# Will this change to a Trainium2 kernel pass its check?

The kernel runs 3 model parts in a row (glmedge, zamba, falcon3) on the 8 cores of one Trainium2 chip. It is written with Tile and Bass and kept as a source tree under src/, which a build step joins into one file. The check builds it, runs it in the instruction-level simulator with the race detector on, and compares the outputs with a reference. The source before the change passes.

## The change

~~~diff
--- a/src/common/stream.py
+++ b/src/common/stream.py
@@ -1,4 +1,4 @@
-RUN = 128
+RUN = 512
 class Stream:
     DEPTH = 16
     def __init__(self, k):
--- a/src/schedule.py
+++ b/src/schedule.py
@@ -32,9 +32,9 @@
     t = k.t
     k.sp_id, k.pool_id = k.sp.partition_id(), k.pool.partition_id()
     issue = k.stream.issue
-    issue("constants", load.constants(k), k.act, run=2048)
-    issue("loads1", [*load.block(k, 0), *load.attention(k, 0), *load.block(k, 1), *load.block(k, 2), *load.attention(k, 1)], run=2048)
-    issue("loads2", [*load.out(k), *load.residual(k), *load.ffn(k, "gate", 0), *load.ffn(k, "up", 0)], run=2048)
+    issue("constants", load.constants(k), k.act)
+    issue("loads1", [*load.block(k, 0), *load.attention(k, 0), *load.block(k, 1), *load.block(k, 2), *load.attention(k, 1)])
+    issue("loads2", [*load.out(k), *load.residual(k), *load2.constants(k), *load.ffn(k, "gate", 0), *load.ffn(k, "up", 0)])
     consts.build(k)
     qkv.double(k)
     for b in BLOCKS:
@@ -87,9 +87,10 @@
         do(project.product, 2)
         do(ffn.up, 0, 0)
         do(project.pack, 2)
+        do(taps.spread)
     x.gather(t("x1g2")[:], t("pay2")[:])
     issue("loads3", [k.stream.hold("pay0"), *load.ffn(k, "gate", 1), *load.ffn(k, "up", 1), *load.down(k)])
-    issue("loads4", [*load2.constants(k), *load2.first(k), *load2.gate(k)])
+    issue("loads4", [*load2.first(k), *load2.gate(k)])
     with section(k, "ffn01") as do:
         do(ffn.stats, 1)
         do(ffn.gate, 1, 0)
@@ -184,7 +185,7 @@
     for b in (1, 2):
         x.rows(0, b, t(f"res2{b}")[:])
     setup3.zeros(k)
-    issue("loads7", load3.values(k), run=256)
+    issue("loads7", load3.values(k))
     with section(k, "products3") as do:
         do(scan.mix, 1, 0)
         do(scan.fades, 1, 1)
@@ -203,7 +204,7 @@
         do(qkv3.fold)
     x.to_pair(t("q3g")[:], t("q3s")[:])
     x.rows(1, 0, t("res30")[:])
-    issue("loads8", [*load3.keys(k, 2), *load3.keys(k, 3)], run=256)
+    issue("loads8", [*load3.keys(k, 2), *load3.keys(k, 3)])
     with section(k, "scan2") as do:
         do(scan.mix, 2, 0)
         do(scan.fades, 2, 1)
--- a/src/zamba/load.py
+++ b/src/zamba/load.py
@@ -3,9 +3,9 @@
 from src.zamba import config as c
 def constants(k):
     t, i, pid = k.t, k.ins, k.sp_id
-    taps, rw = t("taps"), t("rows")
+    taps, rw = t("taps4"), t("rows")
     for first, base, offset, n in ((0, 0, pid * 512, 512), (512, 4096, pid // 2 * 64, 64), (576, 4352, pid // 2 * 64, 64)):
-        yield "taps", taps[:, :, first : first + n], i["zamba_taps"][:, bass.ds(offset + base, n)].partition_broadcast(128)
+        yield "taps4", taps[:, first : first + n], i["zamba_taps"][:, bass.ds(offset + base, n)]
     for j, name in enumerate(("dt_bias", "a_log", "skip")):
         yield "rows", rw[:, j, :], i[f"zamba_{name}"][:].partition_broadcast(128)
 def first(k):
--- a/src/zamba/plan.py
+++ b/src/zamba/plan.py
@@ -9,6 +9,7 @@
         a.place(f"wo2{n}", m.W_O2 + n * 4096, [P, c.OCH, 512])
     o = m.CONST + 3328
     a.place("taps", o, [P, c.TAPS, c.WIDE])
+    a.place("taps4", m.W_D + 16384, [c.TAPS, c.WIDE])
     a.place("rows", o + 5120, [P, 3, 8])
     a.place("dtb", o + 5184, [P, 8], F32)
     a.place("decay", o + 5216, [P, 8], F32)
--- a/src/zamba/taps.py
+++ b/src/zamba/taps.py
@@ -1,5 +1,14 @@
 from src.common.types import ACTF, ALU, P
 from src.zamba import config as c
+def spread(k):
+    for j in range(c.TAPS):
+        row = k.t("ident")[0 : c.TAPS, j : j + 1].broadcast_to([c.TAPS, P])
+        for first, n, lane in ((0, c.VAL, k.act), (c.VAL, 128, k.dve)):
+            bank, cols = k.mm.hold(k.pe), slice(first, first + n)
+            full = k.pe.tick(k.pe.matmul(bank.f32[:, 0:n], lhsT=row, rhs=k.t("taps4")[:, cols], start=True, stop=True))
+            lane.wait(full)
+            copy = lane.copy if lane is k.act else lane.tensor_copy
+            bank.free(lane.tick(copy(k.t("taps")[:, j, cols], bank.f32[:, 0:n])))
 def weigh(k, b):
     now, u, out, last = k.now, k.t(f"u{b % 2}"), k.t(f"tapped{b % 2}"), k.t("tapped")
     ready = [*now.get(f"u{b % 2} narrow"), *now.get(f"u{b % 2} wide")]
~~~

## Review

The diff raises RUN in src/common/stream.py from 128 to 512 and drops run= arguments from several issue calls. This look at that file asks how RUN, DEPTH and hold decide the queue, the waits and the semaphore counts of each load.

~~~text
$ cat -n src/common/stream.py | sed -n '1,60p'
1	RUN = 128
2	class Stream:
3	    DEPTH = 16
4	    def __init__(self, k):
5	        self.k, self.turn = k, 0
6	        self.sems = [k.tc.alloc_semaphore(f"load{i}") for i in range(self.DEPTH)]
7	    def issue(self, name, loads, lane=None, run=RUN):
8	        k, done, landed, held = self.k, {}, {}, []
9	        queue = lane.eng if lane else k.sp
10	        with k.nc.allow_non_contiguous_dma(reason="columns of weights and small constants"):
11	            with k.tc.tile_critical(name=name, done=done):
12	                for tensor, place, source in loads:
13	                    if source is None:
14	                        queue.clobber_nop([queue.lower_ap(place)])
15	                        held.append(k.arena[tensor][:])
16	                        continue
17	                    sem = self.sems[self.turn % self.DEPTH]
18	                    self.turn += 1
19	                    count = landed.get(id(sem), 0)
20	                    if count:
21	                        queue.wait_ge(sem, count)
22	                    for to, of in pieces(place, source, run):
23	                        queue.dma_start(out=to, in_=of).then_inc(sem, 16)
24	                        count += 16
25	                    landed[id(sem)] = count
26	                    done.setdefault((sem, count), []).extend([k.arena[tensor][:], *held])
27	                    held = []
28	    def hold(self, tensor):
29	        place = self.k.arena[tensor][:]
30	        return tensor, place, None
31	def pieces(place, source, run):
32	    width = place.shape[-1]
33	    for first in range(0, width, run):
34	        at = (slice(None),) * (len(place.shape) - 1) + (slice(first, min(first + run, width)),)
35	        yield place[at], source[at]
~~~

RUN only sets the piece width per dma_start; one semaphore of 16 serves each load, with a wait_ge on its reuse inside one issue. The diff places taps4 at m.W_D + 16384: which lines of src place tiles from W_D?

~~~text
$ grep -rnE 'W_D\b|CONST\b|taps4|"taps"|W_O2\b' src
src/schedule.py:26:    consts.place(k, m.CONST)
src/common/plan.py:1:W_QKV, W_O1, W_G, W_U, W_D, W_U1, W_U2 = 0, 16384, 24576, 49152, 73728, 98304, 114688
src/common/plan.py:2:W_Z2, W_O2, W_3, KT = W_QKV, W_G, W_G + 16384, W_G + 32768
src/common/plan.py:3:CACHE_V, CACHE_K, W_O3 = W_U1, W_O1, W_D + 16384
src/common/plan.py:4:G_3 = W_D
src/common/plan.py:5:CONST = 119296
src/common/plan.py:6:A1 = CONST + 12288
src/zamba/plan.py:9:        a.place(f"wo2{n}", m.W_O2 + n * 4096, [P, c.OCH, 512])
src/zamba/plan.py:10:    o = m.CONST + 3328
src/zamba/plan.py:11:    a.place("taps", o, [P, c.TAPS, c.WIDE])
src/zamba/taps.py:10:        marks.append(lane.tick(lane.tensor_tensor(dst, u[:], k.t("taps")[:, j, :], ALU.mult)))
src/zamba/load.py:6:    taps, rw = t("taps"), t("rows")
src/zamba/load.py:8:        yield "taps", taps[:, :, first : first + n], i["zamba_taps"][:, bass.ds(offset + base, n)].partition_broadcast(128)
src/glmedge/plan.py:6:    for i, at in enumerate((m.A2, m.A2 + 4096, m.W_D)):
src/glmedge/plan.py:13:        a.place(f"wd{n}", m.W_D + n * 6144, [P, c.FCH, 512])
~~~

The grep showed src/common/plan.py setting W_D to 73728 and W_O3 to W_D + 16384, the very offset of taps4, while src/glmedge/plan.py:6 and :13 place tiles from W_D. What shapes and names do the tiles there have, and do any reach taps4?

~~~text
$ cat -n src/glmedge/plan.py | sed -n '1,60p'
1	from src.common import plan as m
2	from src.common.types import F32, P
3	from src.glmedge import config as c
4	def place(a):
5	    a.place("wo1", m.W_O1, [P, c.CHUNKS, c.SLICE])
6	    for i, at in enumerate((m.A2, m.A2 + 4096, m.W_D)):
7	        a.place(f"hT{i}", at, [P, c.CHUNKS, P])
8	    for i in range(2):
9	        a.place(f"wqkv{i}", m.W_QKV + i * 8192, [P, c.CHUNKS // 2, c.QKV])
10	        a.place(f"wg{i}", m.W_G + i * 12288, [P, c.CHUNKS, 384])
11	        a.place(f"wu{i}", m.W_U + i * 12288, [P, c.CHUNKS, 384])
12	    for n in range(4):
13	        a.place(f"wd{n}", m.W_D + n * 6144, [P, c.FCH, 512])
14	    for b in range(c.BLOCKS):
15	        a.place(f"in{b}", m.W_U1 + b * 4096, [P, c.D])
16	        a.place(f"recv{b}", m.A1 + b * 4352, [P, 8, 272])
17	        a.place(f"mixg{b}", m.A3 + b * 4096, [P, 8, 2, P])
18	        a.place(f"x1g{b}", m.A4 + b * 4352, [P, 8, 272])
19	        a.place(f"mixs{b}", m.A8 + b * 512, [P, 2, P])
20	        a.place(f"pay{b}", m.A8 + 1536 + b * 544, [P, 272])
21	    for i in range(2):
22	        a.place(f"part{i}", m.A2 + i * 4352, [P, 8, 272])
23	        a.place(f"sil{i}", m.A6 + i * 768, [P, 384])
24	        a.place(f"hid{i}", m.A6 + 1536 + i * 1536, [P, c.FF])
25	        a.place(f"hidT{i}", m.A6 + 4608 + i * 1536, [P, c.FCH, P])
26	    o = m.A5
27	    a.place("qkT", o, [P, 3, 3, P])
28	    a.place("v1", o + 2304, [P, 3, P])
29	    a.place("qkb0", o + 3072, [P, 3, P])
30	    a.place("qkb1", m.W_U1 + 13056, [P, 3, P])
31	    a.place("rot0", m.W_U1 + 12288, [P, 3, 64], F32)
32	    a.place("rot1", o + 3840, [P, 3, 64], F32)
33	    a.place("rot2", o + 4608, [P, 3, 32, 2], F32)
34	    for i, at in enumerate((o + 5376, m.A6)):
35	        a.place(f"prob{i}", at, [P, 2, 384], F32)
36	        a.place(f"probn{i}", at + 3072, [P, 2, 384])
37	        a.place(f"probT{i}", at + 4608, [P, 2, 3, P])
38	    a.place("x_sl", m.A7, [P, 3, c.SLICE])
39	    for b in range(c.BLOCKS):
40	        a.place(f"res1{b}", m.A7 + 1536 + b * 1024, [P, c.SLICE], F32)
41	        a.place(f"res2{b}", m.A7 + 4608 + b * 512, [P, c.SLICE])
42	    s = m.A8 + 3168
43	    for i, name in enumerate([f"r{n}{b}" for n in range(1, 5) for b in range(3)] + ["soft0", "soft1", "ss4", "r5", "soft3"]):
44	        a.place(name, s + 32 * i, [P, 8], F32)
45	    a.place("gains", s + 544, [P, 32], F32)
46	    for i in range(2):
47	        a.place(f"xb{i}", s + 672 + i * 512, [P, c.SLICE])
48	    a.place("tree", m.CACHE_K, [P, 4, 256], F32)
49	    a.place("graw", s + 2720, [32, P])
50	    a.place("cos1", s + 2976, [P, 3, 32])
51	    a.place("sin1", s + 3168, [P, 3, 32])
52	    a.place("cos2", m.A9 + 1024, [P, 3, 64])
53	    a.place("junk", m.A9, [P, 512])
54	    a.place("wide", m.A4 + 8704, [P, c.D])
~~~

Those lines place wd2 at 73728 + 2 x 6144 = 86016, with 6144-byte strides, so wd2 shares 90112 onward with taps4. Open hazards: wd2 overwriting taps4, spread reading before its load, bank or semaphore counts. In src/schedule.py, what stands around spread and loads3?

~~~text
$ cat -n src/schedule.py | sed -n '1,80p'
1	from src.common import consts
2	from src.common import plan as m
3	from src.common.exchange import Exchange
4	from src.common.lanes import section
5	from src.common.types import BF
6	from src.falcon3 import attend as attend3
7	from src.falcon3 import hand, keys
8	from src.falcon3 import load as load3
9	from src.falcon3 import out as out3
10	from src.falcon3 import plan as plan3
11	from src.falcon3 import qkv as qkv3
12	from src.falcon3 import setup as setup3
13	from src.glmedge import attend, down, enter, ffn, load, project, qkv
14	from src.glmedge import plan as plan1
15	from src.zamba import gate, inproj, scan, setup, steps, taps
16	from src.zamba import load as load2
17	from src.zamba import plan as plan2
18	BLOCKS = range(3)
19	def run(k):
20	    place(k)
21	    with k.tc.manual_schedule():
22	        start(k)
23	        layer1(k)
24	        layer2(k)
25	def place(k):
26	    consts.place(k, m.CONST)
27	    plan1.place(k.arena)
28	    plan2.place(k.arena)
29	    plan3.place(k.arena)
30	    k.y = [[k.nc.dram_tensor(f"y{layer}_{b}", [128, 8, 256], BF)[:] for b in BLOCKS] for layer in range(2)]
31	def start(k):
32	    t = k.t
33	    k.sp_id, k.pool_id = k.sp.partition_id(), k.pool.partition_id()
34	    issue = k.stream.issue
35	    issue("constants", load.constants(k), k.act, run=2048)
36	    issue("loads1", [*load.block(k, 0), *load.attention(k, 0), *load.block(k, 1), *load.block(k, 2), *load.attention(k, 1)], run=2048)
37	    issue("loads2", [*load.out(k), *load.residual(k), *load.ffn(k, "gate", 0), *load.ffn(k, "up", 0)], run=2048)
38	    consts.build(k)
39	    qkv.double(k)
40	    for b in BLOCKS:
41	        k.pool.memset(t(f"pay{b}")[:], 0.0)
42	    buffers = [t(f"{name}{b}")[:] for name in ("mixg", "x1g", "recv") for b in BLOCKS] + [t(n)[:] for n in ("h3g", "q3g", "m3g", "y3g", "land")]
43	    k.exchange = Exchange(k, buffers + k.y[0] + k.y[1], 25)
44	def layer1(k):
45	    t, x, issue = k.t, k.exchange, k.stream.issue
46	    with section(k, "attention") as do:
47	        do(consts.columns, 26)
48	        for b in BLOCKS:
49	            do(enter.columns, b)
50	            do(enter.stats, b)
51	            do(qkv.products, b, 0)
52	        do(qkv.products, 0, 1)
53	        do(qkv.split, 0)
54	        do(qkv.products, 1, 1)
55	        do(qkv.columns, 0)
56	        do(attend.scores, 0)
57	        do(attend.weigh, 0)
58	        do(qkv.split, 1)
59	        do(qkv.products, 2, 1)
60	        do(attend.turn, 0)
61	        do(attend.mix, 0)
62	        do(qkv.columns, 1)
63	        do(attend.scores, 1)
64	        do(qkv.split, 2)
65	        do(attend.weigh, 1)
66	        do(qkv.columns, 2)
67	        do(attend.turn, 1)
68	        do(attend.scores, 2)
69	        do(attend.mix, 1)
70	        do(attend.weigh, 2)
71	    x.columns(0)
72	    x.columns(1)
73	    with section(k, "project0") as do:
74	        do(project.product, 0)
75	        do(attend.turn, 2)
76	        do(attend.mix, 2)
77	        do(project.pack, 0)
78	    x.gather(t("x1g0")[:], t("pay0")[:])
79	    x.columns(2)
80	    with section(k, "project1") as do:
~~~

The plan lines show wd2 over taps4; the loader's own order and its guard are still open. This grep follows the names tick, hold, wait and free from the spread function in the diff, and section from src/schedule.py: where in src are they defined?

~~~text
$ grep -rnE 'def (section|tick|hold|wait|free|place|copy|now|load|down|spread|double|build)\b|class |ident\b|tile_critical' src
src/schedule.py:25:def place(k):
src/common/partial.py:30:        mm = k.pe.matmul(bank.f32[:, 0:256], lhsT=k.t("ident")[:], rhs=received[:, r, 0:256], start=r == 0, stop=r == 7)
src/common/ctx.py:4:class Ctx:
src/common/arena.py:5:class Arena:
src/common/arena.py:11:    def place(self, name, offset, shape, dtype=BF):
src/common/arena.py:22:class Bank:
src/common/arena.py:29:    def free(self, *marks):
src/common/arena.py:32:class Ring:
src/common/arena.py:35:    def hold(self, lane):
src/common/stream.py:2:class Stream:
src/common/stream.py:11:            with k.tc.tile_critical(name=name, done=done):
src/common/stream.py:28:    def hold(self, tensor):
src/common/lanes.py:2:class Lane:
src/common/lanes.py:10:    def tick(self, inst):
src/common/lanes.py:14:    def wait(self, *marks):
src/common/lanes.py:19:class Section:
src/common/lanes.py:39:def section(k, name):
src/common/lanes.py:43:    with k.tc.tile_critical(name=name, done=done):
src/common/consts.py:6:def place(k, offset):
src/common/consts.py:8:    for name in ("ident", "upper", "ones", "cbias", "fbias", "shift0", "shift1", "shift2", "back0", "back1", "back2"):
src/common/consts.py:16:def build(k):
src/common/consts.py:18:    select(k, t("ident")[:], 0, -1, 1, ALU.is_equal, 0.0, 1.0)
src/common/consts.py:35:    full = k.pe.tick(k.pe.transpose(bank.bf[:, 0:rows], k.t("graw")[0:rows, :], k.t("ident")[0:rows, 0:rows]))
src/common/exchange.py:4:class Exchange:
src/common/payload.py:7:        turned = k.pe.transpose(bank.bf[:, j * P : (j + 1) * P], src[:, j * P : (j + 1) * P], k.t("ident")[:])
src/build.py:43:class Module:
src/build.py:112:            self.edit(n.lineno, line.index(n.name.encode(), line.index(b"class " if isinstance(n, ast.ClassDef) else b"def ", n.col_offset) + 4), n.name, self.prefix + n.name)
src/build.py:158:def load(name):
src/build.py:181:    def place(name):
src/zamba/plan.py:4:def place(a):
src/zamba/steps.py:43:    full = k.pe.tick(k.pe.transpose(bank.bf[0:72, 0:P], k.t("rsp")[:], k.t("ident")[:]))
src/zamba/taps.py:16:    shifts = [(t(f"shift{j}"), tapped[:, j, :]) for j in range(3)] + [(t("ident"), t("tapped")[:])]
src/zamba/taps.py:36:        flip = k.pe.transpose(bank.bf[0:64, i * P : (i + 1) * P], k.t("pg")[:, 64 * i : 64 * i + 64], k.t("ident")[:])
src/zamba/scan.py:17:            mm = k.pe.matmul(heads, lhsT=t("ident")[:], rhs=later, start=False, stop=True)
src/glmedge/plan.py:4:def place(a):
src/glmedge/enter.py:14:            flip = k.pe.transpose(bank.bf[:, i * P : (i + 1) * P], x[:, ch * P : (ch + 1) * P], k.t("ident")[:])
src/glmedge/ffn.py:35:        flip = k.pe.transpose(bank.bf[:, i * P : (i + 1) * P], hid[:, first : first + P], k.t("ident")[:])
src/glmedge/attend.py:12:        full = k.pe.tick(k.pe.matmul(s[:, b * P : n], lhsT=t("ident")[:], rhs=t("cbias")[:], start=False, stop=True))
src/glmedge/attend.py:40:            last = k.pe.transpose(flip[:, h, r, :], probn[:, h, r * P : (r + 1) * P], k.t("ident")[:])
src/glmedge/load.py:27:def down(k):
(50 lines in all)
~~~

The lines showed start and layer1 up to line 80 only, so the neighbours of spread stay open, and the list put Lane, Section and section in src/common/lanes.py. What do tick, wait and the section's done list record, and does a section wait for earlier loads?

~~~text
$ cat -n src/common/lanes.py | sed -n '1,60p'
1	from contextlib import contextmanager
2	class Lane:
3	    def __init__(self, tc, eng, name):
4	        self.eng, self.sem = eng, tc.alloc_semaphore(name)
5	        self.start()
6	    def __getattr__(self, name):
7	        return getattr(self.eng, name)
8	    def start(self):
9	        self.count, self.seen = 0, {}
10	    def tick(self, inst):
11	        inst.then_inc(self.sem, 1)
12	        self.count += 1
13	        return self, self.count
14	    def wait(self, *marks):
15	        for lane, count in filter(None, marks):
16	            if self.seen.get(id(lane), 0) < count:
17	                self.eng.wait_ge(lane.sem, count)
18	                self.seen[id(lane)] = count
19	class Section:
20	    def __init__(self, k):
21	        self.k, self.used, self.ends, self.spans, self.marks = k, {}, {}, {}, {}
22	        self.stage = set()
23	    def post(self, name, *marks):
24	        self.marks[name] = marks
25	    def get(self, name):
26	        return self.marks.get(name, ())
27	    def do(self, stage, *args):
28	        before, self.stage = [lane.count for lane in self.k.lanes], set()
29	        stage(self.k, *args)
30	        for name in self.stage:
31	            span = self.spans.setdefault(name, {})
32	            span.update((i, lane.count) for i, lane in enumerate(self.k.lanes) if lane.count > before[i])
33	    def ends_of(self, name):
34	        if name in self.ends:
35	            return self.ends[name]
36	        span = self.spans.get(name) or {i: lane.count for i, lane in enumerate(self.k.lanes) if lane.count}
37	        return [(self.k.lanes[i], count) for i, count in span.items()]
38	@contextmanager
39	def section(k, name):
40	    for lane in k.lanes:
41	        lane.start()
42	    done, k.now = {}, Section(k)
43	    with k.tc.tile_critical(name=name, done=done):
44	        yield k.now.do
45	        for lane in k.lanes:
46	            if lane.count:
47	                done[lane.sem, lane.count] = []
48	        for tensor, whole in k.now.used.items():
49	            for lane, count in k.now.ends_of(tensor):
50	                done.setdefault((lane.sem, count), []).append(whole)
51	    k.now = None
~~~

Each section restarts the lane counts and hands the last count of a tensor's stages to done, so taps4 closes at spread's counts. Whether such marks make loads3 wait is open. How does src/common/arena.py make overlapping tiles, and how does hold order bank reuse?

~~~text
$ cat -n src/common/arena.py | sed -n '1,60p'
1	from concourse import mybir
2	from src.common.types import BF, F32, P
3	KB = 1024
4	BASE, SIZE = 16512, 212_800
5	class Arena:
6	    def __init__(self, nc, stack):
7	        self.nc, self.tensors, self.spans = nc, {}, {}
8	        left = nc._sbuf_addr_for_side("left")
9	        stack.enter_context(nc.sbuf_tensor("arena", [P, BASE - left + SIZE], mybir.dt.uint8))
10	        self.banks = [nc.alloc_psum_tensor(f"bank{i}", [P, 512], F32) for i in range(8)]
11	    def place(self, name, offset, shape, dtype=BF):
12	        size = 4 if dtype == F32 else 2
13	        for n in shape[1:]:
14	            size *= n
15	        assert offset % 32 == 0 and offset + size <= SIZE, (name, offset, size)
16	        assert name not in self.tensors, name
17	        self.spans[name] = (offset, offset + size)
18	        self.tensors[name] = self.nc.alloc_sbuf_tensor_at(name, list(shape), dtype, offset=BASE + offset)
19	        return self.tensors[name]
20	    def __getitem__(self, name):
21	        return self.tensors[name]
22	class Bank:
23	    def __init__(self, k, name, handle):
24	        self.k, self.name, self.handle = k, name, handle
25	        self.f32, self.bf = handle[:], handle[:].bitcast(BF)
26	    def resume(self):
27	        self.k.now.used.setdefault(self.name, self.handle[:])
28	        return self
29	    def free(self, *marks):
30	        self.k.last(self.name, *marks)
31	        self.k.held.discard(self.name)
32	class Ring:
33	    def __init__(self, k, banks):
34	        self.k, self.banks, self.turn = k, banks, 0
35	    def hold(self, lane):
36	        for _ in self.banks:
37	            handle = self.banks[self.turn % len(self.banks)]
38	            self.turn += 1
39	            if handle.name not in self.k.held:
40	                break
41	        else:
42	            raise AssertionError("every bank of the ring is held")
43	        name = handle.name
44	        self.k.held.add(name)
45	        self.k.now.used[name] = handle[:]
46	        lane.wait(*self.k.now.ends.get(name, ()))
47	        return Bank(self.k, name, handle)
~~~

The ring skips held banks, raises an error when each is held, and makes the lane wait for the marks of the last free in the same section. Arena keeps byte spans; how they are used was not shown. What do Ctx.t, last and mm in src/common/ctx.py do with tiles, marks and banks?

~~~text
$ cat -n src/common/ctx.py | sed -n '1,60p'
1	from src.common.arena import Arena, Ring
2	from src.common.lanes import Lane
3	from src.common.stream import Stream
4	class Ctx:
5	    def __init__(self, tc, ins, outs, stack):
6	        nc = tc.nc
7	        self.tc, self.nc, self.ins, self.outs, self.stack = tc, nc, ins, outs, stack
8	        engines = (nc.tensor, nc.scalar, nc.vector, nc.gpsimd)
9	        self.lanes = [Lane(tc, eng, name) for eng, name in zip(engines, ("pe", "act", "dve", "pool"))]
10	        self.pe, self.act, self.dve, self.pool = self.lanes
11	        self.sp, self.now, self.held, self.qkv, self.acc = nc.sync, None, set(), {}, None
12	        self.arena = Arena(nc, stack)
13	        self.stream = Stream(self)
14	        self.mm = Ring(self, self.arena.banks[0:4])
15	        self.tr = Ring(self, self.arena.banks[4:6])
16	        self.sm = Ring(self, self.arena.banks[6:8])
17	    def t(self, name):
18	        if self.now:
19	            self.now.used[name] = self.arena[name][:]
20	            self.now.stage.add(name)
21	        return self.arena[name]
22	    def last(self, name, *marks):
23	        self.now.ends[name] = marks
~~~

Ctx.t records each tile in the section's used list and stage, and mm holds banks 0 to 3, but the byte spans' use was not shown. Overlap of taps4 and wd2 rests on tile_critical: what do the docs say it waits for, and how does done release tiles?

~~~text
$ grep -rnE 'tile_critical|clobber_nop|manual_schedule|overlap.*(tensor|address|byte)|done=' docs
(library or docs, not printed)
~~~

The grep in docs/trainium-docs/programming-models/02-tile.md pointed to lines 140 to 180: done= values start from zero at the section's entry, and tensors that alloc_sbuf_tensor_at gives common bytes but differing names count as aliases at body edges. Whether a load body with done waits for aliased readers is open: what do lines 137 to 176 say?

~~~text
$ cat -n docs/trainium-docs/programming-models/02-tile.md | sed -n '137,180p'
(library or docs, not printed)
~~~

The page says that with done= Tile holds an access in the body back for earlier work on that tensor, that at a body's edges it orders tensors which alloc_sbuf_tensor_at gives common bytes but differing names as aliases, and that listed counts start at entry. Arena.place calls alloc_sbuf_tensor_at under separate names, which covers wd2 after taps4. Open: held mm banks at spread, and early rows and taps bytes. Which lines hold or free mm banks or place constants by offset?

~~~text
$ grep -rnE 'mm\.hold|bank\.free|\.resume\(|\boffset \+|offset \+=|arena\.place|acc\b.*(hold|free)|"rows"|broadcast_to|def (constants|up|gate|product|spread)\(' src
src/common/partial.py:2:def product(k, name, xT, weight, chunks, quarters, *marks):
src/common/partial.py:5:        bank = k.mm.hold(k.pe)
src/common/partial.py:15:        bank.free(ends[-1])
src/common/partial.py:28:    bank = k.mm.hold(k.pe)
src/common/arena.py:15:        assert offset % 32 == 0 and offset + size <= SIZE, (name, offset, size)
src/common/arena.py:17:        self.spans[name] = (offset, offset + size)
src/common/consts.py:10:        offset += 256
src/common/consts.py:12:    a.place("sel", offset + 96, [72, 8])
src/common/consts.py:13:    a.place("nsel", offset + 128, [72, 8])
src/common/consts.py:14:    a.place("mhalf", offset + 160, [P, 8], F32)
src/common/consts.py:15:    return offset + 192
src/common/consts.py:38:    bank.free(ready)
src/common/payload.py:10:    wide = gains.unsqueeze(2).broadcast_to([P, n, P])
src/common/payload.py:12:    bank.free(ready)
src/zamba/inproj.py:7:def product(k, b, name, n):
src/zamba/inproj.py:8:    x, w, bank = k.t(f"x1g{b}"), k.t(name), k.mm.hold(k.pe)
src/zamba/inproj.py:24:    bank.free(ready)
src/zamba/inproj.py:31:    bank.free(ready)
src/zamba/inproj.py:33:def gate(k, b):
src/zamba/inproj.py:38:    bank.free(ready)
src/zamba/setup.py:3:    t, rows = k.t, k.t("rows")
src/zamba/gate.py:7:    summed = k.dve.tick(k.dve.tensor_tensor(m, k.acc.resume().f32, t("vskip")[:], ALU.add))
src/zamba/gate.py:8:    k.acc.free(summed)
src/zamba/gate.py:27:        stat = k.dve.tick(k.dve.tensor_copy(t(name)[:, :, 256:258].bitcast(F32), t("ss4")[:, 0:1].unsqueeze(1).broadcast_to([P, 8, 1])))
src/zamba/gate.py:39:    bank.free(ready)
src/zamba/plan.py:12:    a.place("rows", o + 5120, [P, 3, 8])
src/zamba/steps.py:38:    bank.free(run)
src/zamba/steps.py:47:    bank.free(ready)
src/zamba/steps.py:52:    wide = lambda a: a.unsqueeze(2).broadcast_to([P, 8, 64])
src/zamba/taps.py:21:        bank = k.mm.hold(k.pe)
src/zamba/taps.py:28:        bank.free(ready)
src/zamba/taps.py:41:    bank.free(ready)
src/zamba/load.py:4:def constants(k):
src/zamba/load.py:6:    taps, rw = t("taps"), t("rows")
src/zamba/load.py:8:        yield "taps", taps[:, :, first : first + n], i["zamba_taps"][:, bass.ds(offset + base, n)].partition_broadcast(128)
src/zamba/load.py:10:        yield "rows", rw[:, j, :], i[f"zamba_{name}"][:].partition_broadcast(128)
src/zamba/load.py:18:def gate(k):
src/zamba/scan.py:12:            pick = lambda name: t(name)[:, 4 * q + h : 4 * q + h + 1].broadcast_to([72, P])
src/zamba/scan.py:16:            later = t("fbias")[:].unsqueeze(1).broadcast_to([P, 4, P])
src/zamba/scan.py:21:        bank.free(ready)
(86 lines in all)
~~~

The lines put consts' last bytes at most 11 x 256 + 192 = 3008 past CONST, below taps at 3328, so early rows and taps miss them. Whether mm is wholly held at spread was not shown. Which functions hold mm banks across stages, and what is VAL, the split width in spread?

~~~text
$ grep -rnE 'k\.mm\.hold|^[A-Z0-9_, ]*\bVAL\b|def (up|gate|product|products|pack)\(|partial\.product|k\.acc\b|k\.qkv\b|held\b' src
src/common/partial.py:2:def product(k, name, xT, weight, chunks, quarters, *marks):
src/common/partial.py:5:        bank = k.mm.hold(k.pe)
src/common/partial.py:28:    bank = k.mm.hold(k.pe)
src/common/ctx.py:11:        self.sp, self.now, self.held, self.qkv, self.acc = nc.sync, None, set(), {}, None
src/common/arena.py:31:        self.k.held.discard(self.name)
src/common/arena.py:39:            if handle.name not in self.k.held:
src/common/arena.py:42:            raise AssertionError("every bank of the ring is held")
src/common/arena.py:44:        self.k.held.add(name)
src/common/stream.py:8:        k, done, landed, held = self.k, {}, {}, []
src/common/stream.py:15:                        held.append(k.arena[tensor][:])
src/common/stream.py:26:                    done.setdefault((sem, count), []).extend([k.arena[tensor][:], *held])
src/common/stream.py:27:                    held = []
src/zamba/config.py:4:VAL = HEADS * HE
src/zamba/inproj.py:7:def product(k, b, name, n):
src/zamba/inproj.py:8:    x, w, bank = k.t(f"x1g{b}"), k.t(name), k.mm.hold(k.pe)
src/zamba/inproj.py:33:def gate(k, b):
src/zamba/gate.py:7:    summed = k.dve.tick(k.dve.tensor_tensor(m, k.acc.resume().f32, t("vskip")[:], ALU.add))
src/zamba/gate.py:8:    k.acc.free(summed)
src/zamba/gate.py:23:    full, ends = partial.product(k, name, t("mT"), "wo2", c.OCH, quarters, *now.get("mT"))
src/zamba/taps.py:21:        bank = k.mm.hold(k.pe)
src/zamba/load.py:18:def gate(k):
src/zamba/scan.py:39:    k.acc = k.mm.hold(k.pe) if r == 0 else k.acc.resume()
src/zamba/scan.py:42:        out = k.acc.f32[:, h * 64 : (h + 1) * 64]
src/glmedge/down.py:4:def product(k, b, *quarters):
src/glmedge/down.py:7:    full, ends = partial.product(k, f"part{i}", k.t(f"hidT{i}"), "wd", c.FCH, quarters, *ready)
src/glmedge/down.py:18:def pack(k, b):
src/glmedge/project.py:4:def product(k, b):
src/glmedge/project.py:5:    t, mix, bank = k.t, k.t(f"mixg{b}"), k.mm.hold(k.pe)
src/glmedge/project.py:15:def pack(k, b):
src/glmedge/ffn.py:7:def gate(k, b, n):
src/glmedge/ffn.py:13:def up(k, b, n):
src/glmedge/ffn.py:22:def product(k, b, name):
src/glmedge/ffn.py:23:    x, w, bank = k.t(f"x1g{b}"), k.t(name), k.mm.hold(k.pe)
src/glmedge/attend.py:7:    banks = [k.mm.hold(k.pe), k.mm.hold(k.pe)] if b == 2 else [k.sm.hold(k.pe)] * 2
src/glmedge/attend.py:48:    t, bank, i = k.t, k.mm.hold(k.pe), b % 2
src/glmedge/qkv.py:3:def products(k, b, h):
src/glmedge/qkv.py:6:        k.qkv[b] = k.mm.hold(k.pe)
src/glmedge/qkv.py:9:        mm = k.pe.matmul(k.qkv[b].f32, lhsT=hT[:, 8 * h + ch, :], rhs=w[:, ch, :], start=h == ch == 0, stop=h == 1 and ch == 7)
src/glmedge/qkv.py:14:    t, bank, full = k.t, k.qkv[b], k.now.get(f"qkv{b}")[0]
src/falcon3/attend.py:15:    t, bank = k.t, k.mm.hold(k.pe)
(46 lines in all)
~~~

The list showed that project and ffn products hold one mm bank each and attend two at block 2, and that config sets VAL to HEADS * HE without its number. Their frees were not shown, so full holding at spread and VAL's size stay open. What does the check return?

## Verdict

1. The change stages tap rows in taps4, spreads them by PE through mm banks into taps during the third project section, moves the tap and row loads into loads2, and makes 512 columns the load piece width.
2. taps4 starts at 73728 + 16384 = 90112; wd2 (glmedge/plan.py:13) spans 86016 to 92160, so loads3 overwrites it. Before, taps had its own bytes. Now, by the Tile page (lines 153-154), an access in a done= body waits for earlier work on its tensor, and at the body's edges also on an alias: a tensor that alloc_sbuf_tensor_at gave common bytes and a differing name, as Arena.place does for taps4 and wd2. Ctx.t lists taps4, and lanes.py:48-50 gives it the counts at spread's end. Closed; loads3 stands later, so no cycle shows.
3. spread before its load: loads2 precedes it, and stream.py:26 lists taps4 at the full count. Closed.
4. Counts: pieces add 16 each, reuse waits for the whole count (stream.py:19-25), and Tile counts the semaphores listed in done= from the section's entry. Closed.
5. Early rows and taps: consts.py ends by CONST + 3008, below taps at CONST + 3328. The other CONST placements are those in zamba/plan.py. Closed for these tiles.
6. Banks: arena.py:29-47 makes PE wait for the copy that freed a bank. A ring wholly held would raise an error; frees in ffn and project were not read. Open, likely harmless.
7. VAL was seen as HEADS * HE, likely 512, which with 128 covers the 640 columns. Open, likely harmless. The one-hot row likely copies each tap exactly.
8. The wd2 overlap weighs most and is ordered, so the kernel likely passes.

Forecast: passes.

## The check

~~~text
tile_stack_glmedge_zamba_falcon3.py: 41 modules, 1551 lines
Relative error of output 0 in the simulator: 4.263e-03
Relative error of output 1 in the simulator: 6.478e-03
Relative error of output 2 in the simulator: 7.307e-03
1 passed
~~~

## What the pass rests on

The check passed with relative errors of 4.263e-03 to 7.307e-03, so the spread result and the bank supply held in that run. The overlap of wd2 with taps4 relies on spread standing ahead of loads3. Which exact lines stand around spread, loads3 and the ffn01 section in src/schedule.py?

~~~text
$ cat -n src/schedule.py | sed -n '78,125p'
78	    x.gather(t("x1g0")[:], t("pay0")[:])
79	    x.columns(2)
80	    with section(k, "project1") as do:
81	        do(project.product, 1)
82	        do(project.pack, 1)
83	    x.gather(t("x1g1")[:], t("pay1")[:])
84	    with section(k, "project2") as do:
85	        do(ffn.stats, 0)
86	        do(ffn.gate, 0, 0)
87	        do(project.product, 2)
88	        do(ffn.up, 0, 0)
89	        do(project.pack, 2)
90	        do(taps.spread)
91	    x.gather(t("x1g2")[:], t("pay2")[:])
92	    issue("loads3", [k.stream.hold("pay0"), *load.ffn(k, "gate", 1), *load.ffn(k, "up", 1), *load.down(k)])
93	    issue("loads4", [*load2.first(k), *load2.gate(k)])
94	    with section(k, "ffn01") as do:
95	        do(ffn.stats, 1)
96	        do(ffn.gate, 1, 0)
97	        do(ffn.up, 1, 0)
98	        do(ffn.turn, 0, 0)
99	        do(ffn.stats, 2)
100	        do(ffn.gate, 2, 0)
101	        do(ffn.up, 2, 0)
102	        do(ffn.turn, 1, 0)
103	        do(ffn.gate, 0, 1)
104	        do(ffn.up, 0, 1)
105	        do(ffn.gate, 1, 1)
106	        do(ffn.turn, 0, 1)
107	        do(down.product, 0, 0, 1, 2, 3)
108	    x.scatter(t("recv0")[:, :, 0:256], t("part0")[:, :, 0:256])
109	    with section(k, "ffn2") as do:
110	        do(ffn.up, 1, 1)
111	        do(ffn.turn, 2, 0)
112	        do(ffn.gate, 2, 1)
113	        do(ffn.turn, 1, 1)
114	        do(down.product, 1, 0, 1)
115	        do(down.leave, 0)
116	        do(down.product, 1, 2)
117	        do(down.pack, 0)
118	        do(down.product, 1, 3)
119	        do(ffn.up, 2, 1)
120	    x.gather(t("x1g0")[:], t("pay0")[:])
121	    x.scatter(t("recv1")[:, :, 0:256], t("part1")[:, :, 0:256])
122	    setup.start(k)
123	def layer2(k):
124	    t, x, issue = k.t, k.exchange, k.stream.issue
125	    with section(k, "down2") as do:
~~~

Those lines put spread last in project2 at line 90, with loads3 at line 92 and ffn01 opening at line 94, each line occurring once there. The grep listed down in src/glmedge/load.py at line 27. Does it load wd2, and over which bytes?

~~~text
$ cat -n src/glmedge/load.py | sed -n '1,40p'
1	from concourse import bass
2	from src.common.loads import rows
3	from src.glmedge import config as c
4	def block(k, b):
5	    yield f"in{b}", k.t(f"in{b}")[:], k.ins["glmedge_x"][b * 128 : (b + 1) * 128, :]
6	def constants(k):
7	    t, i, graw = k.t, k.ins, k.t("graw")
8	    first = 0
9	    for name, n in (("glmedge_g_a", 16), ("glmedge_g_m", 2), ("zamba_g_a", 2), ("falcon3_g_a", 2), ("zamba_g_o", 4)):
10	        yield "graw", graw[first : first + n, :], i[name].rearrange("(k p) -> k p", p=128)
11	        first += n
12	    yield "cos1", t("cos1")[:], rows(i["glmedge_cos"])
13	    yield "sin1", t("sin1")[:], rows(i["glmedge_sin"])
14	def residual(k):
15	    yield "x_sl", k.t("x_sl")[:], rows(k.ins["glmedge_x"][:, bass.ds(k.sp_id * 256, 256)])
16	def attention(k, h):
17	    i, w, ch = k.ins, k.t(f"wqkv{h}"), slice(8 * h, 8 * h + 8)
18	    yield f"wqkv{h}", w[:, :, 0:256], rows(i["glmedge_w_q"])[:, ch, :]
19	    yield f"wqkv{h}", w[:, :, 256:384], rows(i["glmedge_w_k"])[:, ch, :]
20	    yield f"wqkv{h}", w[:, :, 384:512], rows(i["glmedge_w_v"])[:, ch, :]
21	def out(k):
22	    yield "wo1", k.t("wo1")[:], rows(k.ins["glmedge_w_o"])
23	def ffn(k, name, n):
24	    w = rows(k.ins[f"glmedge_w_{name}"])[:, :, 384 * n : 384 * n + 384]
25	    for ch in (slice(0, 8), slice(8, 16)):
26	        yield f"w{name[0]}{n}", k.t(f"w{name[0]}{n}")[:, ch, :], w[:, ch, :]
27	def down(k):
28	    for n in range(4):
29	        yield f"wd{n}", k.t(f"wd{n}")[:], rows(k.ins["glmedge_w_down"])[:, :, 512 * n : 512 * n + 512]
~~~

The lines of down showed that it loads wd0 to wd3 whole, so wd2 at 86016 to 92160 covers taps4 at 90112 onward. This trial moves spread from project2, ahead of loads3, to the head of ffn01, behind it. Does the read of taps4 then find bytes of wd2?

In src/schedule.py spread stands at line 90, before loads3 at line 92, so Tile's alias order makes the wd2 load wait until PE has read taps4 from the shared bytes. With spread moved behind loads3, into the section ffn01, the same alias order works the other way: the wd2 load comes first and overwrites taps4, and the matmul then reads weights of wd2 in place of the tap rows. The kernel should fail with a bad read of taps4 bytes last written through wd2.

~~~diff
--- a/src/schedule.py
+++ b/src/schedule.py
@@ -87,11 +87,11 @@
         do(project.product, 2)
         do(ffn.up, 0, 0)
         do(project.pack, 2)
-        do(taps.spread)
     x.gather(t("x1g2")[:], t("pay2")[:])
     issue("loads3", [k.stream.hold("pay0"), *load.ffn(k, "gate", 1), *load.ffn(k, "up", 1), *load.down(k)])
     issue("loads4", [*load2.first(k), *load2.gate(k)])
     with section(k, "ffn01") as do:
+        do(taps.spread)
         do(ffn.stats, 1)
         do(ffn.gate, 1, 0)
         do(ffn.up, 1, 0)
~~~

The build succeeds and the simulator stops with a bad read: a PE matmul of spread reads taps4, whose bytes were last written through wd2, reported as potentially conflicting.

~~~text
tile_stack_glmedge_zamba_falcon3.py: 41 modules, 1551 lines
E   concourse.bass_interp.WorkerFailure: Worker process crashed during simulation: 1 (exit code 1), 2 (exit code 1), 3 (exit code 1), 4 (exit code 1), 5 (exit code 1), 6 (exit code 1), 7 (exit code 1), 8 (exit code 1)
E   Worker 1 raised RuntimeError: Attempt to read data for sbuf tensor timed_kernel/taps4_204 (id: 117) accessed memory that's potentially conflicting with
E     - timed_kernel/wd2_121 (debug: Some(OpDebugInfo(OpDebugInfoData { op_name: None, tensorizer_id: None, filename: Some("tile_stack_glmedge_zamba_falcon3.py"), lineno: Some(30), bass_funcname: Some("common_arena__Arena.place"), kernel_name: Some("test_tile_stack_glmedge_zamba_falcon3:timed_kernel"), 
E    [len(self.mem_ids) = 185]
E   caused by RuntimeError: in instruction I-922: OpDebugInfo(OpDebugInfoData { op_name: None, tensorizer_id: None, filename: Some("tile_stack_glmedge_zamba_falcon3.py"), lineno: Some(1161), bass_funcname: Some("zamba_taps__spread"), kernel_name: Some("test_tile_stack_glmedge_zamba_falcon3:timed_kernel"), 
E   (The other workers' errors are in this exception's `raised`, and on stderr.)
1 failed
~~~

## Why

The passing change keeps taps4 at offset 90112, inside wd2, which spans 86016 to 92160. In src/schedule.py, spread stands in section project2, ahead of loads3, whose load.down writes wd2. With spread moved behind loads3, into ffn01, worker 1 reported an instruction of spread reading taps4 from memory potentially conflicting with wd2. That run bears out that the position of spread relative to loads3 matters. The runs do not isolate the wait that holds the wd2 load back until taps4 has been read, nor the 512-column pieces, the early rows load or the supply of mm banks; the pass covers these together.

In these runs, values put ahead of loads3 on bytes that its load.down overwrites held where their readers were written ahead of loads3, and the read failed where taps4's reader was written behind it.

Read before the verdict: src/common/stream.py:1-60, src/glmedge/plan.py:1-60, src/schedule.py:1-80, src/common/lanes.py:1-60, src/common/arena.py:1-60, src/common/ctx.py:1-60, docs/trainium-docs/programming-models/02-tile.md:137-180.
